# Will this change to a Trainium2 kernel pass its check?

The kernel runs 3 model parts in a row (pythia1b, helium, granmoe) on the 8 cores of one Trainium2 chip. It is written with Tile and Bass and kept as a source tree under src/, which a build step joins into one file. The check builds it, runs it in the instruction-level simulator with the race detector on, and compares the outputs with a reference. The source before the change passes.

## The change

~~~diff
--- a/src/common/banks.py
+++ b/src/common/banks.py
@@ -10,8 +10,14 @@
         self.ring = [Bank(nc, i) for i in range(8)]
         self.turn = 0
     def next(self, section):
-        bank = self.ring[self.turn % 8]
+        bank = self.ring[self.turn % len(self.ring)]
         self.turn += 1
         section.banks[bank.tensor.name] = bank
         return bank
+    def hold(self, section, n):
+        held = [self.next(section) for _ in range(n)]
+        self.ring, self.turn = [bank for bank in self.ring if bank not in held], 0
+        return held
+    def release(self, held):
+        self.ring, self.turn = self.ring + held, 0
 
--- a/src/granmoe/plan.py
+++ b/src/granmoe/plan.py
@@ -12,7 +12,7 @@
         self.angle_row = a("tail", 4992, "g_angle_row", [1, 64], BF, (0, 6))
         self.w_o = a("mlp", 36864, "g_w_o", [P, 1024], BF, (8, 10))
         self.keys = [a("hm", 3072 * j, f"g_keys{j}", [P, 24, 64], BF, (8, 9)) for j in range(3)]
-        self.v = [a("early", 20608 + 3072 * j, f"g_v{j}", [P, 24, 64], BF, (9, 10)) for j in range(3)]
+        self.v = [a("att", 5376 + 3072 * j, f"g_v{j}", [P, 24, 64], BF, (5, 10)) for j in range(3)]
         self.kt = a("early", 0, "g_kt", [P, PAIRS, KEYS], BF, (9, 10))
         self.y1 = a("small", 0, "g_y1", [P, K, ROWS], BF, (0, 11))
         self.sq = a("early", 14720, "g_sq", [P, K, ROWS], BF, (10, 10))
--- a/src/helium/config.py
+++ b/src/helium/config.py
@@ -1,6 +1,6 @@
 ROWS, K = 192, 16
 FF = [128] * 6 + [112]
-PARTS = [(0, 512), (512, 368)]
+UNITS = sum(FF)
 EPS = 1e-6
 LAST = slice(168, 192)
 
--- a/src/helium/gate.py
+++ b/src/helium/gate.py
@@ -1,46 +1,44 @@
 from src.common.names import ACT, ALU, P
 from src.common.order import wait
 from src.helium.config import FF, K, ROWS
-ORDER = [2 * r + j for j in range(2) for r in range(8)]
-def step(k, w, f, out, i):
-    nc, p, n, c = k.nc, k.he, FF[f], ORDER[i]
-    weights = w[f // 4][:, c, f % 4 * P:f % 4 * P + n]
-    return nc.tensor.matmul(out, lhsT=weights, rhs=p.h[c % 2][:, c // 2, :], start=i == 0, stop=i == K - 1)
-def products(k, s, f):
+LAST = 4
+def step(k, f, out, i):
     nc, p, n = k.nc, k.he, FF[f]
-    bank = k.banks.next(s)
-    wait(nc.tensor, bank.free)
-    outs = [bank.f[0:n, 0:ROWS], bank.f[0:n, ROWS:2 * ROWS]]
-    for w, out in zip((p.w_gate, p.w_up), outs):
-        for i in range(K):
-            inst = step(k, w, f, out, i)
-    done = k.pe.up(inst)
-    s.frees(done, p.w_gate[f // 4], p.w_up[f // 4], *p.h)
-    return (bank, bank), outs, done
-def first_products(k, s, gains):
+    j, r = divmod(i, 8)
+    for h, w in enumerate((p.w_gate, p.w_up)):
+        inst = nc.tensor.matmul(out[0:n, ROWS * h:ROWS * (h + 1)], lhsT=w[j][:, r, P * f:P * f + n], rhs=p.h[j][:, r, :], start=i + h == 0, stop=i == K - 1, skip_group_check=True)
+    return inst
+def products(k, s, gains, between):
     nc, p = k.nc, k.he
-    banks = [k.banks.next(s) for _ in range(2)]
+    banks = k.banks.hold(s, len(FF))
     wait(nc.tensor, *(bank.free for bank in banks))
-    outs = [bank.f[:, 0:ROWS] for bank in banks]
-    for i in range(K):
+    for i in range(K - LAST):
+        if i in between:
+            between[i](k.pe.up(inst))
         wait(nc.tensor, gains[i])
-        for w, out in zip((p.w_gate, p.w_up), outs):
-            inst = step(k, w, 0, out, i)
-    return banks, outs, k.pe.up(inst)
-def finish(k, s, f, banks, outs, done, root):
+        for f, bank in enumerate(banks):
+            inst = step(k, f, bank.f, i)
+    between[K - LAST](k.pe.up(inst))
+    wait(nc.tensor, *gains[K - LAST:])
+    marks = []
+    for f, bank in enumerate(banks):
+        for i in range(K - LAST, K):
+            inst = step(k, f, bank.f, i)
+        marks.append(k.pe.up(inst))
+    s.frees(marks[-1], *p.w_gate, *p.w_up, *p.h)
+    k.banks.release(banks)
+    return list(zip(banks, marks))
+def finish(k, s, f, bank, done, root):
     nc, p, n = k.nc, k.he, FF[f]
     g, u = p.g[f % 2], p.u[f % 2]
     wait(nc.vector, done, root, k.mark.get(("g", f % 2)))
-    banks[0].free = k.dve.up(nc.vector.tensor_tensor(out=g[0:n], in0=outs[0], in1=p.root[0:n], op=ALU.mult))
-    wait(nc.scalar, banks[0].free)
+    m = k.dve.up(nc.vector.tensor_tensor(out=g[0:n], in0=bank.f[0:n, 0:ROWS], in1=p.root[0:n], op=ALU.mult))
+    wait(nc.scalar, m)
     b = k.act.up(nc.scalar.activation(out=g[0:n], in_=g[0:n], func=ACT.Silu))
-    banks[1].free = k.dve.up(nc.vector.tensor_tensor(out=u[0:n], in0=outs[1], in1=p.root[0:n], op=ALU.mult))
-    wait(nc.vector, b, banks[1].free)
+    bank.free = k.dve.up(nc.vector.tensor_tensor(out=u[0:n], in0=bank.f[0:n, ROWS:2 * ROWS], in1=p.root[0:n], op=ALU.mult))
+    wait(nc.vector, b, bank.free)
     there = k.dve.up(nc.vector.tensor_tensor(out=p.hid[f][0:n], in0=g[0:n], in1=u[0:n], op=ALU.mult))
     k.mark["g", f % 2] = there
     s.frees(there, p.hid[f], g, u, p.root)
     s.frees(b, g)
-def tiles(k, s, which, root):
-    for f in which:
-        finish(k, s, f, *products(k, s, f), root)
 
--- a/src/helium/load.py
+++ b/src/helium/load.py
@@ -1,14 +1,9 @@
 from src.common.names import P
-from src.helium.config import PARTS
 def tiles(ap):
     return ap.rearrange("(k p) n -> p k n", p=P)
-def gate_up(k, part):
-    first, n = PARTS[part]
-    loads = []
-    for t, name in ((k.he.w_gate[part], "helium_w_gate"), (k.he.w_up[part], "helium_w_up")):
-        src = tiles(k.ins[name][:, first:first + n])
-        loads += [(t, t[:, c:c + 8, :], src[:, c:c + 8, :]) for c in (0, 8)]
-    return loads
+def gate_up(k, j):
+    both = ((k.he.w_gate[j], "helium_w_gate"), (k.he.w_up[j], "helium_w_up"))
+    return [(t, t[:, r:r + 4, :], k.ins[name][:, :].rearrange("(r j p) n -> j p r n", j=2, p=P)[j, :, r:r + 4, :]) for r in (0, 4) for t, name in both]
 def down(k):
     p, w = k.he, k.ins["helium_w_down"]
     loads = [(p.w_down[i], p.w_down[i][:], tiles(w[256 * i:256 * i + 256, :])) for i in range(3)]
--- a/src/helium/plan.py
+++ b/src/helium/plan.py
@@ -1,20 +1,20 @@
 from src.common.names import BF, F32, P
-from src.helium.config import FF, K, PARTS, ROWS
+from src.helium.config import FF, ROWS, UNITS
 class Plan:
     def __init__(self, k):
         a = k.arena.place
-        self.w_gate = [a("early", at, f"w_gate{i}", [P, K, PARTS[i][1]], BF, (3, 8)) for i, at in enumerate((0, 32768))]
-        self.w_up = [a("early", at, f"h_w_up{i}", [P, K, PARTS[i][1]], BF, (3, 8)) for i, at in enumerate((16384, 44544))]
+        self.w_gate = [a("early", 28160 * j, f"w_gate{j}", [P, 8, UNITS], BF, (3, 8)) for j in range(2)]
+        self.w_up = [a("early", 28160 * j + 14080, f"h_w_up{j}", [P, 8, UNITS], BF, (3, 8)) for j in range(2)]
         self.w_down = [a("mlp", 8192 * (1 + i), f"h_w_down{i}", [P, 2, 2048], BF, (8, 9)) for i in range(3)]
         self.w_down.append(a("mlp", 32768, "h_w_down3", [P, 1, 2048], BF, (8, 9)))
         self.g = [a("early", 56320 + 768 * i, f"g{i}", [P, ROWS], F32, (8, 8)) for i in range(2)]
         self.u = [a("early", 57856 + 768 * i, f"u{i}", [P, ROWS], F32, (8, 8)) for i in range(2)]
         self.root = a("early", 59392, "root", [P, ROWS], F32, (8, 8))
-        self.sq = [a("att", 11520 + 1536 * i, f"sq{i}", [P, 4, ROWS], BF, (8, 8)) for i in range(2)]
-        self.acc = [a("part", 0 + 1536 * i, f"h_acc{i}", [P, 2, ROWS], F32, (8, 8)) for i in range(2)]
+        self.sq = [a("hm", 9216 + 1536 * i, f"sq{i}", [P, 4, ROWS], BF, (8, 8)) for i in range(2)]
+        self.acc = [a("small", at, f"h_acc{i}", [P, 2, ROWS], F32, (8, 8)) for i, at in enumerate((9472, 1408))]
         self.sums = a("small", 11008, "h_sums", [P, ROWS], BF, (8, 8))
         self.seen = a("small", 9472, "h_seen", [1, 16], BF, (10, 10))
-        self.h = [a("att", 5376 + 3072 * j, f"h{j}", [P, 8, ROWS], BF, (8, 8)) for j in range(2)]
+        self.h = [a("part", 3072 * j, f"h{j}", [P, 8, ROWS], BF, (8, 8)) for j in range(2)]
         self.hid = [a("hid", 384 * f, f"h_hid{f}", [P, ROWS], BF, (8, 9)) for f in range(len(FF))]
         self.part = [a("part", 6144 + 3072 * j, f"h_part{j}", [P, 8, ROWS], BF, (9, 10)) for j in range(2)]
         self.recv = [a("late", 3072 * j, f"h_recv{j}", [P, 8, ROWS], BF, (9, 11)) for j in range(2)]
--- a/src/pythia1b/plan.py
+++ b/src/pythia1b/plan.py
@@ -42,7 +42,7 @@
         self.pt = [a("att", 3840, "pt_early", [P, 2, HALF], BF, (4, 4)), a("att", 13056, "pt_late", [P, 3, HALF], BF, (4, 4))]
         self.mix = [a("att", 1536, "mix_early", [P, 2, HALF], BF, (4, 10)), a("att", 4608, "mix_late", [P, 2, HALF], BF, (4, 5))]
         self.hid = [[a("hid", 3072 * (1 - h) + 384 * f, f"hid{h}{f}", [P, HALF], BF, (4, 5) if h else (6, 10)) for f in range(FF_TILES)] for h in range(2)]
-        self.part = [[a("part", 3072 * j, f"part{h}{j}", [P, 8, HALF], BF, (5, 6) if h else (10, 11)) for j in range(2)] for h in range(2)]
+        self.part = [[a("part", 3072 * j, f"part{h}{j}", [P, 8, HALF], BF, (5, 6) if h else (9, 11)) for j in range(2)] for h in range(2)]
         self.recv = [None, [a("late", 3072 * j, f"recv1{j}", [P, 8, HALF], BF, (0, 6)) for j in range(2)]]
         self.recv[0] = [a(*at, f"recv0{j}", [P, 8, HALF], BF, life) for j, (at, life) in enumerate(((("att", 2304), (7, 11)), (("mlp", 24576), (10, 11))))]
         self.y = [a("late", 6144 + 3072 * j, f"y{j}", [P, 8, HALF], BF, (0, 10)) for j in range(2)]
--- a/src/schedule.py
+++ b/src/schedule.py
@@ -51,7 +51,7 @@
 def attention_and_late_rows(k):
     p = k.py
     with Section(k) as s:
-        k.stream.run(s, helium_load.gate_up(k, 0) + granmoe_load.projections(k))
+        k.stream.run(s, helium_load.gate_up(k, 0))
         rest = scores.emit(k, s)
         up.tiles(k, s, LATE, (0,))
         project.turn_values(k, s)
@@ -68,6 +68,7 @@
         up.tiles(k, s, LATE, (6, 7))
         s.frees(k.mark["scores"], p.q, p.k)
     with Section(k) as s:
+        k.stream.run(s, granmoe_load.cache(k, "v") + granmoe_load.projections(k))
         tables.residual(k, s)
         rotation.spread(k, s)
     rotation.emit(k)
@@ -83,53 +84,53 @@
         up.tiles(k, s, EARLY, (0,))
         wait(k.nc.vector, k.mark["hid", EARLY, 0])
         fold.tile_on_dve(k, s, LATE, 0)
-        up.tiles(k, s, EARLY, (1, 2))
+        up.tiles(k, s, EARLY, (1, 2, 3))
         fold.tile_on_dve(k, s, LATE, 1)
-        up.tiles(k, s, EARLY, (3, 4))
+        up.tiles(k, s, EARLY, (4,))
     for j in range(2):
         k.x.gather_tiles(p.y[j][:], p.own[LATE][j][:])
 def helium(k):
-    p = k.py
+    nc, p = k.nc, k.py
     with Section(k) as s:
         last = [(f, *up.product(k, s, EARLY, f)) for f in (5, 6, 7)]
         up.finish(k, s, EARLY, *last[0])
-        wait(k.nc.sync, last[-1][-1])
-        k.stream.run(s, helium_load.gate_up(k, 1))
         gains = helium_norm.gains(k, s, 0)
         for one in last[1:]:
             up.finish(k, s, EARLY, *one)
-        k.nc.scalar.preload_act_table(ACT.Sqrt)
         gains += helium_norm.gains(k, s, 1)
+        nc.scalar.preload_act_table(ACT.Sqrt)
+        wait(nc.scalar, last[-1][-1])
         total = helium_norm.squares(k, s)
-        first = [gate.first_products(k, s, gains), *(gate.products(k, s, f) for f in (1, 2))]
-        rows.turn(k, s, p.own[LATE], (0, 1), p.rows[LATE], p.rows[LATE][:, :, 0])
-        root = helium_norm.root(k, s, total)
-        for f, made in enumerate(first):
-            gate.finish(k, s, f, *made, root)
-        gate.tiles(k, s, (3,), root)
-        k.stream.run(s, helium_load.down(k) + granmoe_load.output(k) + granmoe_load.cache(k, "k"))
+        roots = []
+        made = gate.products(k, s, gains, {
+            3: lambda mark: odd_weights(k, s, mark),
+            9: lambda _: rows.turn(k, s, p.own[LATE], (0, 1), p.rows[LATE], p.rows[LATE][:, :, 0]),
+            12: lambda _: roots.append(helium_norm.root(k, s, total)),
+        })
+        for f, (bank, done) in enumerate(made):
+            gate.finish(k, s, f, bank, done, roots[0])
     rows.send(k, p.late_rows, p.rows[LATE])
     with Section(k) as s:
-        gate.tiles(k, s, (4, 5, 6), root)
         keys.pad(k, s)
-        k.stream.run(s, granmoe_load.cache(k, "v"))
-    with Section(k) as s:
         down.tiles(k, s, EARLY, EVEN[:4])
         helium_down.tiles(k, s, range(8))
     k.x.scatter_parts(k.he.recv[0][:], k.he.part[0][:])
     with Section(k) as s:
         helium_down.tiles(k, s, range(8, 16))
         output.zeros(k, s)
+def odd_weights(k, s, mark):
+    wait(k.nc.sync, mark)
+    k.stream.run(s, helium_load.gate_up(k, 1) + helium_load.down(k) + granmoe_load.output(k) + granmoe_load.cache(k, "k"))
 def granmoe(k):
     p, he = k.py, k.he
     with Section(k) as s:
-        down.tiles(k, s, EARLY, EVEN[4:6])
+        down.tiles(k, s, EARLY, EVEN[4:5])
         helium_fold.tile(k, s, 0)
     k.x.send(k.gr.y1[:], he.own[0][:, LAST], repeat="R p t -> S p R t")
     k.x.scatter_parts(he.recv[1][:], he.part[1][:])
     with Section(k) as s:
         k.nc.scalar.preload_act_table(ACT.Sqrt)
-        down.tiles(k, s, EARLY, EVEN[6:])
+        down.tiles(k, s, EARLY, EVEN[5:])
         down.tiles(k, s, EARLY, ODD[:2])
         h, squared = granmoe_norm.rows(k, s)
         root = granmoe_norm.root(k, s, squared)
@@ -138,15 +139,15 @@
     with Section(k) as s:
         down.tiles(k, s, EARLY, ODD[2:3])
         new, _ = granmoe_project.turn(k, s, there)
+        down.tiles(k, s, EARLY, ODD[3:4])
         folded = helium_fold.tile_on_dve(k, s, 1)
-        down.tiles(k, s, EARLY, ODD[3:4])
+        down.tiles(k, s, EARLY, ODD[4:])
+        helium_fold.arrived(k, s)
+    k.x.scatter_parts(p.recv[EARLY][1][:], p.part[EARLY][1][:])
+    with Section(k) as s:
         rows.turn(k, s, he.own, (0, 1), he.rows, he.rows[:, :, :, 0], folded)
-        helium_fold.arrived(k, s)
+        folded = fold.tile(k, s, EARLY, 0)
     rows.send_tiles(k, he.rows)
-    with Section(k) as s:
-        down.tiles(k, s, EARLY, ODD[4:])
-        folded = fold.tile_on_dve(k, s, EARLY, 0)
-    k.x.scatter_parts(p.recv[EARLY][1][:], p.part[EARLY][1][:])
     with Section(k) as s:
         turned = keys.pairs(k, s, range(12))
         wait(k.nc.sync, turned[5])
@@ -168,7 +169,7 @@
 def ends(k):
     p = k.py
     with Section(k) as s:
-        warm.fill(k, s, 20)
+        warm.fill(k, s, 34)
         output.finish(k, s)
     k.nc.scalar.dma_start(out=k.outs[2][:, :], in_=k.gr.rows[:])
     rows.store(k, [ENG.SP], [(k.nc.sync, k.he.rows[:].rearrange("p t j r f -> p t (j r f)"), k.outs[1][:, :]),
~~~

## Review

The diff changes several functions of src/schedule.py: it moves stream.run calls, adds odd_weights, and lets one Section span the gate products. In which Sections and in what order do the loads, gate products, sends and scatters stand in the unchanged file around the helium hunk?

~~~text
$ cat -n src/schedule.py | sed -n '44,123p'
44	    with Section(k) as s:
45	        for name, marks in zip(("w_k", "w_q", "w_v"), (k.stream.run(s, w) for w in load.projections(k))):
46	            for i, mark in enumerate(marks):
47	                k.mark[name, i] = mark
48	        k.stream.run(s, load.weights(k))
49	        vectors, more = norm.emit(k, s)
50	        project.emit(k, s, vectors, more)
51	def attention_and_late_rows(k):
52	    p = k.py
53	    with Section(k) as s:
54	        k.stream.run(s, helium_load.gate_up(k, 0) + granmoe_load.projections(k))
55	        rest = scores.emit(k, s)
56	        up.tiles(k, s, LATE, (0,))
57	        project.turn_values(k, s)
58	        for one in rest:
59	            scores.divide(k, s, *one)
60	        up.tiles(k, s, LATE, (1, 2))
61	        mix.turn(k, s, LATE)
62	        up.tiles(k, s, LATE, (3,))
63	        mix.values(k, s, LATE)
64	        up.tiles(k, s, LATE, (4,))
65	        mix.turn(k, s, EARLY)
66	        up.tiles(k, s, LATE, (5,))
67	        mix.values(k, s, EARLY)
68	        up.tiles(k, s, LATE, (6, 7))
69	        s.frees(k.mark["scores"], p.q, p.k)
70	    with Section(k) as s:
71	        tables.residual(k, s)
72	        rotation.spread(k, s)
73	    rotation.emit(k)
74	    with Section(k) as s:
75	        down.tiles(k, s, LATE, EVEN)
76	    k.x.scatter_parts(p.recv[LATE][0][:], p.part[LATE][0][:])
77	    with Section(k) as s:
78	        down.tiles(k, s, LATE, ODD)
79	    k.x.scatter_parts(p.recv[LATE][1][:], p.part[LATE][1][:])
80	def late_exchange(k):
81	    p = k.py
82	    with Section(k) as s:
83	        up.tiles(k, s, EARLY, (0,))
84	        wait(k.nc.vector, k.mark["hid", EARLY, 0])
85	        fold.tile_on_dve(k, s, LATE, 0)
86	        up.tiles(k, s, EARLY, (1, 2))
87	        fold.tile_on_dve(k, s, LATE, 1)
88	        up.tiles(k, s, EARLY, (3, 4))
89	    for j in range(2):
90	        k.x.gather_tiles(p.y[j][:], p.own[LATE][j][:])
91	def helium(k):
92	    p = k.py
93	    with Section(k) as s:
94	        last = [(f, *up.product(k, s, EARLY, f)) for f in (5, 6, 7)]
95	        up.finish(k, s, EARLY, *last[0])
96	        wait(k.nc.sync, last[-1][-1])
97	        k.stream.run(s, helium_load.gate_up(k, 1))
98	        gains = helium_norm.gains(k, s, 0)
99	        for one in last[1:]:
100	            up.finish(k, s, EARLY, *one)
101	        k.nc.scalar.preload_act_table(ACT.Sqrt)
102	        gains += helium_norm.gains(k, s, 1)
103	        total = helium_norm.squares(k, s)
104	        first = [gate.first_products(k, s, gains), *(gate.products(k, s, f) for f in (1, 2))]
105	        rows.turn(k, s, p.own[LATE], (0, 1), p.rows[LATE], p.rows[LATE][:, :, 0])
106	        root = helium_norm.root(k, s, total)
107	        for f, made in enumerate(first):
108	            gate.finish(k, s, f, *made, root)
109	        gate.tiles(k, s, (3,), root)
110	        k.stream.run(s, helium_load.down(k) + granmoe_load.output(k) + granmoe_load.cache(k, "k"))
111	    rows.send(k, p.late_rows, p.rows[LATE])
112	    with Section(k) as s:
113	        gate.tiles(k, s, (4, 5, 6), root)
114	        keys.pad(k, s)
115	        k.stream.run(s, granmoe_load.cache(k, "v"))
116	    with Section(k) as s:
117	        down.tiles(k, s, EARLY, EVEN[:4])
118	        helium_down.tiles(k, s, range(8))
119	    k.x.scatter_parts(k.he.recv[0][:], k.he.part[0][:])
120	    with Section(k) as s:
121	        helium_down.tiles(k, s, range(8, 16))
122	        output.zeros(k, s)
123	def granmoe(k):
~~~

The printed Sections show that up.product for tiles 5 to 7, then sync wait, then gate_up(k, 1) stood at lines 94-97, and that stream.run is called with k.stream. Where are the stream, Section, frees, wait and place machinery defined?

~~~text
$ grep -rnE '^class |def (run|frees|wait|place|up|wait_.*|next|__enter__|__exit__|gains|squares|root|turn|pad|cache|projections|output|zeros)\(' src
src/schedule.py:16:def run(tc, ins, outs):
src/common/arena.py:15:class Arena:
src/common/arena.py:28:    def place(self, region, at, name, shape, dtype, phases):
src/common/banks.py:2:class Bank:
src/common/banks.py:8:class Banks:
src/common/banks.py:12:    def next(self, section):
src/common/stream.py:3:class Stream:
src/common/stream.py:22:    def run(self, s, loads):
src/common/order.py:1:class Count:
src/common/order.py:7:    def up(self, inst, after=None, by=1):
src/common/order.py:19:def wait(engine, *marks):
src/common/order.py:25:class Section:
src/common/order.py:28:    def __enter__(self):
src/common/order.py:37:    def frees(self, mark, *tensors):
src/common/order.py:43:    def __exit__(self, *exc):
src/common/setup.py:5:def place(k):
src/common/rows.py:4:def turn(k, s, own, which, rows, out, *marks):
src/common/vectors.py:6:class Vectors:
src/common/vectors.py:23:    def turn(self, s, landed=None):
src/common/exchange.py:6:class Exchange:
src/common/kernel.py:6:class Kernel:
src/pythia1b/mix.py:4:def turn(k, s, half):
src/pythia1b/norm.py:18:def turn(k, s, i, h, reader):
src/pythia1b/norm.py:44:def root(k, s, first, last):
src/pythia1b/plan.py:3:class Plan:
src/pythia1b/load.py:21:def projections(k):
src/pythia1b/rotary.py:8:def turn(k, s, t, there, swap, angles):
src/granmoe/mix.py:6:def turn(k, s, there):
src/granmoe/norm.py:12:def root(k, s, squared):
src/granmoe/output.py:5:def zeros(k, s):
src/granmoe/project.py:16:def turn(k, s, there):
src/granmoe/plan.py:3:class Plan:
src/granmoe/load.py:8:def projections(k):
src/granmoe/load.py:13:def cache(k, which):
src/granmoe/load.py:17:def output(k):
src/granmoe/keys.py:17:def pad(k, s):
src/build.py:43:class Module:
src/build.py:181:    def place(name):
src/helium/norm.py:5:def gains(k, s, j):
src/helium/norm.py:10:def squares(k, s):
(42 lines in all)
~~~

The list puts Count, wait and Section in src/common/order.py and Stream.run in src/common/stream.py; Arena.place is in src/common/arena.py. What does Section do on entry and exit with freed tensors and banks, and how does wait compute its counts?

~~~text
$ cat -n src/common/order.py | sed -n '1,65p'
1	class Count:
2	    def __init__(self, tc, name):
3	        self.name, self.sem = name, tc.alloc_semaphore(name)
4	        self.n = 0
5	        self.entry = 0
6	        self.seen = {}
7	    def up(self, inst, after=None, by=1):
8	        if after is not None and after[1] > after[0].entry:
9	            inst.wait_op(after[0].sem, after[1] - after[0].entry, "sem-ge")
10	        inst.then_inc(self.sem, by)
11	        self.n += by
12	        return self, self.n
13	def flat(marks):
14	    for mark in marks:
15	        if isinstance(mark, list):
16	            yield from flat(mark)
17	        elif mark is not None:
18	            yield mark
19	def wait(engine, *marks):
20	    for mark in flat(marks):
21	        count, value = mark
22	        if value > count.entry and value > count.seen.get(engine, 0):
23	            engine.wait_ge(count.sem, value - count.entry)
24	            count.seen[engine] = value
25	class Section:
26	    def __init__(self, k):
27	        self.k, self.done, self.last, self.constants = k, {}, {}, {}
28	    def __enter__(self):
29	        for count in self.k.counts:
30	            count.entry = count.n
31	            count.seen = {}
32	        self.guard = self.k.tc.tile_critical(done=self.done)
33	        self.guard.__enter__()
34	        self.banks = {}
35	        self.k.section = self
36	        return self
37	    def frees(self, mark, *tensors):
38	        count, value = mark
39	        assert value > count.entry, "a mark from before this section"
40	        for t in tensors:
41	            before = self.last.get((t.name, count.name))
42	            self.last[t.name, count.name] = (count, max(value, before[1] if before else 0), t)
43	    def __exit__(self, *exc):
44	        if exc[0] is None:
45	            for bank in self.banks.values():
46	                for mark in flat([bank.free]):
47	                    if mark[1] > mark[0].entry:
48	                        self.frees(mark, bank.tensor)
49	            for count, value, t in self.last.values():
50	                self.done.setdefault((count.sem, value - count.entry), []).append(t[:])
51	            for count in self.k.counts:
52	                if count.n > count.entry:
53	                    self.done.setdefault((count.sem, count.n - count.entry), [])
54	            if self.done:
55	                self.done[next(iter(self.done))].extend(t[:] for t in self.constants.values())
56	            self.k.section = None
57	        return self.guard.__exit__(*exc)
~~~

The search placed Stream at line 3 and its run method at line 22 of src/common/stream.py, which the diff calls with more loads at once through odd_weights. On which queue does a load go, which semaphore marks it, and what waits before a slot is used again?

~~~text
$ cat -n src/common/stream.py | sed -n '1,50p'
1	from src.common.order import Count, wait
2	LANES = 8
3	class Stream:
4	    def __init__(self, k):
5	        self.nc = k.nc
6	        self.lanes = [Count(k.tc, f"lane{i}") for i in range(LANES)]
7	        self.last = [None] * LANES
8	        self.turn = 0
9	    def load(self, s, tensor, dst, src, queue=None):
10	        i = self.turn % LANES
11	        self.turn += 1
12	        queue = queue or self.nc.sync
13	        wait(queue, self.last[i])
14	        self.last[i] = self.lanes[i].up(queue.dma_start(out=dst, in_=src), by=16)
15	        s.frees(self.last[i], tensor)
16	        return self.last[i]
17	    def batch(self, s, count, loads, queue):
18	        for _, dst, src in loads:
19	            mark = count.up(queue.dma_start(out=dst, in_=src), by=16)
20	        s.frees(mark, *(tensor for tensor, _, _ in loads))
21	        return mark
22	    def run(self, s, loads):
23	        return [self.load(s, tensor, dst, src) for tensor, dst, src in loads]
~~~

Stream.run waits for the previous load on the same lane, lines 9-16 of stream.py; wait drops marks older than the Section, line 22 of order.py. The hazards of the diff are v in att, sq in hm, h_acc in small, h in part, weights in early; a one-bank ring during products; start flags; odd_weights blocking sync. Which tiles lie in those regions and in which phases?

~~~text
$ grep -rnE '(a|place)\(("(att|hm|small|part|early)"|\*)' src
src/common/vectors.py:13:        self.rows = place("part" if self.quad else "const", 0 if self.quad else at, "rows_" + set_name, shape, BF, (0, 1))
src/pythia1b/plan.py:6:        self.w_k = a("early", 0, "w_k", [P, K, 256], BF, (0, 2))
src/pythia1b/plan.py:7:        self.w_q = a("early", 8192, "w_q", [P, K, 256], BF, (0, 2))
src/pythia1b/plan.py:8:        self.w_v = a("early", 16384, "w_v", [P, K, 256], BF, (0, 2))
src/pythia1b/plan.py:9:        self.x = [a("early", 24576 + 4096 * i, f"x{i}", [P, 2048], BF, (0, 1)) for i in range(3)]
src/pythia1b/plan.py:10:        self.xt = a("early", 36864, "xt", [P, K, ROWS], BF, (1, 2))
src/pythia1b/plan.py:11:        self.ha = a("early", 49152, "ha", [P, K, ROWS + 2], BF, (1, 2))
src/pythia1b/plan.py:12:        self.hm = a("hm", 0, "hm", [P, K, ROWS + 2], BF, (1, 6))
src/pythia1b/plan.py:16:        self.stats = a("att", 14208, "stats", [P, 2, 4, 6], F32, (1, 2))
src/pythia1b/plan.py:17:        self.sums = a("att", 14400, "sums", [P, 2], F32, (1, 2))
src/pythia1b/plan.py:18:        self.junk = a("att", 5376, "junk", [P, 2048], BF, (1, 1))
src/pythia1b/plan.py:19:        self.mv = a("att", 14496, "mv", [P, 2, 3], F32, (1, 2))
src/pythia1b/plan.py:20:        self.var = a("att", 14528, "var", [P, 2, 2], F32, (1, 2))
src/pythia1b/plan.py:21:        self.split = a("att", 14560, "split", [P, 2, 2, 3], BF, (1, 2))
src/pythia1b/plan.py:22:        self.mean = a("part", 6144, "mean_bc", [P, ROWS], F32, (2, 8))
src/pythia1b/plan.py:23:        self.root = a("part", 7680, "root_bc", [P, ROWS], F32, (2, 8))
src/pythia1b/plan.py:24:        self.tmp = [a("part", 9216 + 1536 * i, f"tmp{i}", [P, ROWS], F32, (2, 2)) for i in range(2)]
src/pythia1b/plan.py:25:        self.pre = [a("part", 9216 + 768 * i, f"pre{i}", [P, HALF], F32, (3, 8)) for i in range(4)]
src/pythia1b/plan.py:30:        self.xc = a("att", 2304, "xc", [P, 3, 256], BF, (1, 6))
src/pythia1b/plan.py:31:        self.angle_rows = a("att", 1536, "angle_rows", [Q, 2, P], BF, (0, 1))
src/pythia1b/plan.py:32:        self.angles = a("part", 2048, "angles", [Q, 4, 4, 32], BF, (0, 2))
src/pythia1b/plan.py:33:        self.xct = a("att", 0, "xct", [P, 2, ROWS], BF, (0, 11))
src/pythia1b/plan.py:34:        self.cos = a("att", 3840, "cos", [64, ROWS], BF, (0, 2))
src/pythia1b/plan.py:35:        self.sin = a("att", 4608, "sin", [64, ROWS], BF, (0, 2))
src/pythia1b/plan.py:36:        self.k = a("att", 5376, "k", [P, 2, ROWS], BF, (2, 4))
src/pythia1b/plan.py:37:        self.q = a("att", 6912, "q", [P, 2, ROWS], BF, (2, 4))
src/pythia1b/plan.py:38:        self.v = a("att", 8448, "v", [P, 3, 256], BF, (2, 4))
src/pythia1b/plan.py:39:        self.vt = a("part", 0, "vt", [P, 2, ROWS], BF, (2, 4))
src/pythia1b/plan.py:40:        self.turn = a("att", 9984, "turn", [64, 2, ROWS], F32, (2, 2))
src/pythia1b/plan.py:41:        self.p = [a("att", 9984 + 768 * i, f"p{i}", [Q, ROWS], BF, (3, 4)) for i in range(4)]
src/pythia1b/plan.py:42:        self.pt = [a("att", 3840, "pt_early", [P, 2, HALF], BF, (4, 4)), a("att", 13056, "pt_late", [P, 3, HALF], BF, (4, 4))]
src/pythia1b/plan.py:43:        self.mix = [a("att", 1536, "mix_early", [P, 2, HALF], BF, (4, 10)), a("att", 4608, "mix_late", [P, 2, HALF], BF, (4, 5))]
src/pythia1b/plan.py:45:        self.part = [[a("part", 3072 * j, f"part{h}{j}", [P, 8, HALF], BF, (5, 6) if h else (10, 11)) for j in range(2)] for h in range(2)]
src/pythia1b/plan.py:47:        self.recv[0] = [a(*at, f"recv0{j}", [P, 8, HALF], BF, life) for j, (at, life) in enumerate(((("att", 2304), (7, 11)), (("mlp", 24576), (10, 11))))]
src/pythia1b/plan.py:49:        self.own = [[a("small", 6144 + 768 * (1 - h) + 384 * j, f"own{h}{j}", [P, HALF], BF, (5, 11)) for j in range(2)] for h in range(2)]
src/pythia1b/plan.py:51:        self.acc = [a("early", 29824, "acc0", [P, 4, HALF], F32, (10, 10)), a("early", 56320, "acc1", [P, 4, HALF], F32, (6, 6))]
src/pythia1b/plan.py:52:        self.rows = [[a("mlp", 16384 + 4096 * j, f"rows0{j}", [Q, 2, 8, P], BF, (10, 11)) for j in range(2)], a("small", 8448, "rows1", [Q, 2, 1, 256], BF, (6, 11))]
src/granmoe/plan.py:9:        self.sel = a("small", 384, "g_sel", [P, 2, P], BF, (0, 6))
src/granmoe/plan.py:10:        self.swp = a("small", 896, "g_swp", [P, 2, P], BF, (0, 6))
src/granmoe/plan.py:14:        self.keys = [a("hm", 3072 * j, f"g_keys{j}", [P, 24, 64], BF, (8, 9)) for j in range(3)]
(68 lines in all)
~~~

The list showed hm at hm offset 0 in phases 1 to 6, g_keys there in 8 to 9, and no other att tile above 5376 living past phase 4 in the 40 lines printed; 28 lines stayed hidden. Moving sq onto hm makes the engines in helium's norm decisive: which engine writes sq, acc, h, and which banks do squares and root take?

~~~text
$ cat -n src/helium/norm.py | sed -n '1,60p'
1	from src.common import rms, setup
2	from src.common.names import ACT, ALU
3	from src.common.order import wait
4	from src.helium.config import EPS, K, ROWS
5	def gains(k, s, j):
6	    nc, p = k.nc, k.he
7	    marks = [k.dve.up(nc.vector.tensor_scalar_mul(p.h[j][:, r, :], k.py.y[j][:, r, :], k.col("helium_g_m", 2 * r + j))) for r in range(8)]
8	    s.frees(marks[-1], k.py.y[j])
9	    return marks
10	def squares(k, s):
11	    nc, p = k.nc, k.he
12	    read, total = [None, None], None
13	    for c in range(4):
14	        j, r = divmod(4 * c, 8)
15	        sq, acc = p.sq[c % 2], p.acc[min(c, 1)]
16	        wait(nc.scalar, read[c % 2])
17	        there = k.act.up(nc.scalar.activation(out=sq[:], in_=k.py.y[j][:, r:r + 4, :], func=ACT.Square))
18	        s.frees(there, k.py.y[j])
19	        wait(nc.vector, there, total)
20	        read[c % 2] = total = k.dve.up(nc.vector.tensor_tensor(out=acc[:], in0=sq[:, 0:2, :], in1=sq[:, 2:4, :], op=ALU.add))
21	        if c:
22	            total = k.dve.up(nc.vector.tensor_tensor(out=p.acc[0][:], in0=p.acc[0][:], in1=acc[:], op=ALU.add), after=total)
23	    total = k.dve.up(nc.vector.tensor_tensor(out=p.sums[:], in0=p.acc[0][:, 0, :], in1=p.acc[0][:, 1, :], op=ALU.add), after=total)
24	    s.frees(total, *p.sq, *p.acc)
25	    return total
26	def root(k, s, total):
27	    p = k.he
28	    bank = k.banks.next(s)
29	    done = rms.add_squares(k, bank.f[:, 0:ROWS], [p.sums[:]], True, True, bank.free, total)
30	    s.frees(done, p.sums)
31	    there = rms.inverse_root(k, bank, done, bank.f[:, 0:ROWS], p.root[:], 128 * K, setup.eps_column(k, EPS), ACT.Silu)
32	    s.frees(there, p.root)
33	    return there
~~~

Norm shows sq written by the scalar engine after the added wait for the last up product, so hm is guarded; root takes one bank. New hazard from order.py and stream.py: step i=8 reads w_gate[1], loaded in the same Section, with no wait for run's marks. Does Tile order accesses inside tile_critical?

~~~text
$ grep -rnE 'tile_critical|[Cc]ritical section|race detect|[Uu]ninitiali[sz]ed|pending|zero region|has_written' docs
(library or docs, not printed)
~~~

The docs hits point to docs/trainium-docs/programming-models/02-tile.md lines 116-140 on critical sections: between the instructions of one body Tile puts no waits. Engine page 06, lines 154-155, makes h=1 at i=0 overwrite after h=0's start, which closes the flag question. With done=, what do engines wait for at entry, and are loads of the same body ever awaited implicitly?

~~~text
$ cat -n docs/trainium-docs/programming-models/02-tile.md | sed -n '116,176p'
(library or docs, not printed)
~~~

02-tile.md lines 118 and 151-170 say that with done= Tile and the kernel divide the ordering: Tile handles earlier work on the body's tensors and later use of listed tiles, and the kernel orders the body's own instructions against each other. Section is such a body, and odd_weights drops run's marks. Does any other line in src wait for a stream lane mark, so that a PE wait could still cover w_gate[1]?

~~~text
$ grep -rnE 'stream\b|lanes|k\.mark\["?w_|mark\[name|tile_critical|banks\.next.*range|wait\(.*tensor, .*(load|land|there)' src
src/schedule.py:37:        k.stream.batch(s, k.small[5], load.angles(k) + granmoe_load.angles(k), k.nc.scalar)
src/schedule.py:38:        k.stream.batch(s, k.small[0], k.vectors[0].loads(), k.nc.sync)
src/schedule.py:39:        k.stream.batch(s, k.small[1], k.vectors[1].loads(), k.nc.sync)
src/schedule.py:45:        for name, marks in zip(("w_k", "w_q", "w_v"), (k.stream.run(s, w) for w in load.projections(k))):
src/schedule.py:47:                k.mark[name, i] = mark
src/schedule.py:48:        k.stream.run(s, load.weights(k))
src/schedule.py:54:        k.stream.run(s, helium_load.gate_up(k, 0) + granmoe_load.projections(k))
src/schedule.py:97:        k.stream.run(s, helium_load.gate_up(k, 1))
src/schedule.py:110:        k.stream.run(s, helium_load.down(k) + granmoe_load.output(k) + granmoe_load.cache(k, "k"))
src/schedule.py:115:        k.stream.run(s, granmoe_load.cache(k, "v"))
src/common/stream.py:6:        self.lanes = [Count(k.tc, f"lane{i}") for i in range(LANES)]
src/common/stream.py:14:        self.last[i] = self.lanes[i].up(queue.dma_start(out=dst, in_=src), by=16)
src/common/order.py:32:        self.guard = self.k.tc.tile_critical(done=self.done)
src/common/kernel.py:5:from src.common.stream import Stream
src/common/kernel.py:12:        self.stream = Stream(self)
src/common/kernel.py:14:        self.counts = [self.pe, self.act, self.dve, self.pool, *self.small, *self.stream.lanes]
src/pythia1b/project.py:21:        wait(nc.tensor, marks and marks[c], k.mark[name, c // 4])
src/pythia1b/load.py:7:        k.mark["x", i] = k.stream.batch(s, k.small[2 + i], [(p.x[i], p.x[i][:], x[i * P:(i + 1) * P, :])], k.nc.scalar)
src/granmoe/mix.py:19:    wait(nc.tensor, bank.free, there, new)
src/granmoe/project.py:19:    wait(nc.tensor, bank.free, there)
src/granmoe/project.py:29:    new = k.stream.load(s, p.v[2], p.v[2][64:65, :, :], p.vn[:])
src/helium/gate.py:22:    banks = [k.banks.next(s) for _ in range(2)]
~~~

The shared ring holds a single bank while the seven gate banks are held, according to the diff of banks.py, and rows.turn runs at i=9 in that window. How many banks does rows.turn take at once?

~~~text
$ cat -n src/common/rows.py | sed -n '1,40p'
1	from src.common import evacuate, transpose
2	from src.common.names import P
3	Q = 96
4	def turn(k, s, own, which, rows, out, *marks):
5	    nc, n = k.nc, len(which)
6	    bank = k.banks.next(s)
7	    pairs = [(bank.b[0:Q, P * (n * t + i):P * (n * t + i + 1)], own[j][:, Q * t:Q * (t + 1)]) for t in range(2) for i, j in enumerate(which)]
8	    done = transpose.into(k, bank, pairs, P, *marks)
9	    src = bank.b[0:Q, 0:2 * P * n].rearrange("p (t j f) -> p t j f" if len(out.shape) == 4 else "p (t f) -> p t f", t=2, f=out.shape[-1])
10	    there = evacuate.copy(k, nc.vector, bank, done, out, src)
11	    s.frees(done, *(own[j] for j in which))
12	    s.frees(there, rows)
13	def send(k, dst, src):
14	    k.x.send_home(dst[:, :, :, :], lambda r: [(dst[:, t, r, :], src[:, t, 0, :]) for t in range(2)])
15	def send_tiles(k, rows):
16	    k.x.send_home(rows[:], lambda r: [(rows[:, t, j, r], rows[:, t, j, 0]) for t in range(2) for j in range(2)])
17	def store(k, engines, stores):
18	    for _ in k.x.at_home(*engines):
19	        for queue, rows, out in stores:
20	            if len(rows.shape) == 3 and len(out.shape) == 2:
21	                out = out.rearrange("(t p) n -> p t n", p=Q)
22	            queue.dma_start(out=out, in_=rows)
23	def halves(queues, tensors, out):
24	    tiles = out.rearrange("(t p) (r j f) -> t p r j f", p=Q, j=2, f=P)
25	    return [(queues[t], rows[:, t], tiles[t, :, :, j]) for j, rows in enumerate(tensors) for t in range(2)]
~~~

The grep shows pythia1b/project.py line 21 waiting on k.mark for w_k, w_q, w_v; no printed line waits for helium gate loads. Rows.turn takes one bank, so that ring of one looks sufficient there. Which granmoe tiles share small 1408 to 2944, hm 9216 to 12288 or the projections' memory?

~~~text
$ cat -n src/granmoe/plan.py | sed -n '1,50p'
1	from src.common.names import BF, F32, P
2	from src.granmoe.config import K, KEYS, PAIRS, ROWS
3	class Plan:
4	    def __init__(self, k):
5	        a = k.arena.place
6	        self.w_q = a("tail", 0, "g_w_q", [P, K, P], BF, (0, 10))
7	        self.w_kv = a("tail", 2048, "g_w_kv", [P, K, P], BF, (0, 10))
8	        self.rot = a("tail", 4096, "g_rot", [P, 3, P], BF, (0, 10))
9	        self.sel = a("small", 384, "g_sel", [P, 2, P], BF, (0, 6))
10	        self.swp = a("small", 896, "g_swp", [P, 2, P], BF, (0, 6))
11	        self.angles = a("tail", 4864, "g_angles", [P, 64], BF, (5, 6))
12	        self.angle_row = a("tail", 4992, "g_angle_row", [1, 64], BF, (0, 6))
13	        self.w_o = a("mlp", 36864, "g_w_o", [P, 1024], BF, (8, 10))
14	        self.keys = [a("hm", 3072 * j, f"g_keys{j}", [P, 24, 64], BF, (8, 9)) for j in range(3)]
15	        self.v = [a("early", 20608 + 3072 * j, f"g_v{j}", [P, 24, 64], BF, (9, 10)) for j in range(3)]
16	        self.kt = a("early", 0, "g_kt", [P, PAIRS, KEYS], BF, (9, 10))
17	        self.y1 = a("small", 0, "g_y1", [P, K, ROWS], BF, (0, 11))
18	        self.sq = a("early", 14720, "g_sq", [P, K, ROWS], BF, (10, 10))
19	        self.h = a("early", 15104, "g_h", [P, K, ROWS], BF, (10, 10))
20	        self.root = a("early", 15488, "g_root", [P, ROWS], F32, (10, 10))
21	        self.qkv = a("early", 15584, "g_qkv", [P, 2, ROWS], BF, (10, 10))
22	        self.qb = a("early", 15680, "g_qb", [P, PAIRS * 52], BF, (10, 10))
23	        self.vn = a("early", 16928, "g_vn", [ROWS, 64], BF, (10, 10))
24	        self.p = a("early", 17056, "g_p", [48, KEYS], BF, (10, 10))
25	        self.pt = a("early", 17728, "g_pt", [P, 3, 48], BF, (10, 10))
26	        self.mix = a("early", 18016, "g_mix", [P, ROWS], BF, (10, 10))
27	        self.y2 = a("early", 18112, "g_y2", [P, K, ROWS], BF, (11, 11))
28	        self.rows = a("early", 18496, "g_rows", [ROWS, 1024], BF, (11, 11))
29	        self.soft = a("early", 20544, "g_soft", [48, 4], F32, (10, 10))
30	        self.recv = a("small", 3072, "g_recv", [P, 8, 192], BF, (0, 11))
~~~

The diff moves several tiles to new offsets in small, hm, att and part, and Arena.place was found at line 28 of src/common/arena.py. Does place check region sizes and overlapping phases, and does it use alloc_sbuf_tensor_at with a distinct name, so that Tile treats shared bytes as aliases?

~~~text
$ cat -n src/common/arena.py | sed -n '1,60p'
1	from concourse import mybir
2	from src.common.names import BF, F32
3	REGIONS = {
4	    "const": 2752,
5	    "late": 12288,
6	    "small": 12064,
7	    "mlp": 73728,
8	    "early": 61504,
9	    "hm": 12352,
10	    "att": 14592,
11	    "hid": 6144,
12	    "part": 12288,
13	    "tail": 5120,
14	}
15	class Arena:
16	    def __init__(self, nc):
17	        self.nc = nc
18	        self.base, at = (nc.sbuf_base + 31) // 32 * 32, 0
19	        self.guard = nc.sbuf_tensor("arena", [128, sum(REGIONS.values())], mybir.dt.uint8)
20	        self.guard.__enter__()
21	        self.start = {}
22	        for name, size in REGIONS.items():
23	            self.start[name] = at
24	            at += size
25	        self.placed = []
26	    def close(self):
27	        self.guard.__exit__(None, None, None)
28	    def place(self, region, at, name, shape, dtype, phases):
29	        size = {BF: 2, F32: 4}[dtype]
30	        for n in shape[1:]:
31	            size *= n
32	        assert at % 32 == 0 and at + size <= REGIONS[region], (name, at, size, REGIONS[region])
33	        lo = self.start[region] + at
34	        for other, a, b, life in self.placed:
35	            if lo < b and a < lo + size:
36	                assert phases[0] > life[1] or life[0] > phases[1], f"{name} {phases} meets {other} {life}"
37	        self.placed.append((name, lo, lo + size, phases))
38	        return self.nc.alloc_sbuf_tensor_at(name, shape, dtype, offset=self.base + lo)
~~~

Arena.place, lines 28-38, checks sizes and phases and allocates by distinct names; the printed placements of sq, h_acc, g_v, h and the weights pass both checks. No line read holds a wait between the loads of w_gate[1] and h_w_up1 and gate step i=8. What does the check of the changed kernel report?

## Verdict

1. The change splits the gate weights by row-tile parity. odd_weights loads w_gate[1] and h_w_up1 in the same Section whose products reads them from i=8. The old code used that second part in the next Section (schedule.py 97, 113).
2. Section is tile_critical with done= (order.py 32). The Tile page says that Tile orders accesses at the edges of such a body and puts no waits between the body's own instructions. Earlier the edge guarded these reads.
3. Stream.run returns the DMA marks (stream.py 9-23). odd_weights drops them, and products waits for bank.free and for gains, which are DVE marks (helium/norm.py 7). Frees only records marks for the exit. The lane wait stands on sync. rows.turn comes at i=9, after the first read. By contrast, pythia1b/project.py 21 waits on its load marks.
4. The opposite order, the load after the last up product, is covered by the PE mark that sync waits for. The new scalar wait guards sq over hm.
5. Placements: g_v ends at 14592 in att, sq at 12288 in hm, h_acc1 at 2944 below g_recv at 3072; arena.py 32-36 accepts these. The start flag clears the bank's bits in the 32-partition quadrants its matmul writes, and h=1 writes the same partitions, so h=1 overwrites first.
6. rows.turn and root take one bank each, so one free bank likely suffices. The reordered collectives were not opened and stay open with smaller weight.
7. The heaviest risk likely fires: PE reads of w_gate[1] and h_w_up1 are unordered with their DMA writes.

Forecast: data race.

## The check

~~~text
tile_stack_pythia1b_helium_granmoe.py: 49 modules, 1501 lines
E   concourse.bass_interp.WorkerRaceCondition: Worker process crashed during simulation: 1 (exit code 1), 2 (exit code 1), 3 (exit code 1), 4 (exit code 1), 5 (exit code 1), 6 (exit code 1), 8 (exit code 1)
E   Worker 1 raised bass_rust.RaceCondition: Single-core race (core 0)
E   READ(timed_kernel/w_gate1_195) without proper synchronization with prior op WRITE(timed_kernel/w_gate1_195) that updates lane7 to 64, but this READ only waited on lane7 >= 48. The prior op is SDMA packets on HWDGE queue of SP (qSPDynamicHW) engines 0,1,2,3,4,5,6,7,8,9,10,11,12,13,14,15 (#43 on engine 0).
E   Prior Instruction I-1708 :  SP DMACopy wait:S[Pool_88]>=10 out=[dt.bfloat16@timed_kernel/w_gate1_195_set:[[7040, 128], [880, 4], [1, 880]]] in=[dt.bfloat16@helium_w_gate_set+112640:[[880, 128], [225280, 4], [1, 880]]] queue=qSPDynamicHW mode=Copy oob_is_err=True cce_op=AluOpType.bypass single_packet=False ant_dge_precooked=True  update:S[lane7]+=16 layer=timed_kernel
E   Current Instruction I-1795 :  PE Matmult wait:S[DMAHOSTGEN2_88]>=16 out=[dt.float32@bank4_set:[[512, 128], [1, 192]]] in=[dt.bfloat16@timed_kernel/h1_214_set:[[1536, 128], [1, 192]], dt.bfloat16@timed_kernel/w_gate1_195_set:[[7040, 128], [1, 128]]] start_tensor_calc=False stop_tensor_calc=False tile_size=(128, 128) tile_position=(0, 0)  layer=timed_kernel
E   Prior WRITE AP: PhysicalAccessPattern(ap=[[7040, 128], [880, 4], [1, 880]], offset=0, dtype=dt.bfloat16, dynamic_ap_info=None, memref='timed_kernel/w_gate1_195', memsetref='timed_kernel/w_gate1_195_set', shape_register=None, bass_ap=None)
E   Current READ AP: PhysicalAccessPattern(ap=[[7040, 128], [1, 128]], offset=0, dtype=dt.bfloat16, dynamic_ap_info=None, memref='timed_kernel/w_gate1_195', memsetref='timed_kernel/w_gate1_195_set', shape_register=None, bass_ap=None)
E   Shadow view of prior WRITE:1181
E   Shadow view of current READ:1223
E   Prior Instruction Traceback:
E     File "test_sim_stack_pythia1b_helium_granmoe.py", line 1161, in test_tile_stack_pythia1b_helium_granmoe
E       _rtest()
E     File "test_sim_stack_pythia1b_helium_granmoe.py", line 867, in test_tile_stack_pythia1b_helium_granmoe
E       _ret = tile_stack_pythia1b_helium_granmoe_kernel(tc, ins, outs)
E     File "src/main.py:15, in tile_stack_pythia1b_helium_granmoe_kernel
E       schedule__run(tc, ins, outs)
E     File "src/schedule.py:28, in schedule__run
E       schedule__helium(k)
E     File "src/schedule.py:105, in schedule__helium
E       made = helium_gate__products(k, s, gains, {
E     File "src/helium/gate.py:17, in helium_gate__products
E       between[i](k.pe.up(inst))
E     File "src/schedule.py:106, in <lambda>
E     File "src/schedule.py:123, in schedule__odd_weights
E       k.stream.run(s, helium_load__gate_up(k, 1) + helium_load__down(k) + granmoe_load__output(k) + granmoe_load__cache(k, "k"))
E     File "src/common/stream.py:23, in run
E       return [self.load(s, tensor, dst, src) for tensor, dst, src in loads]
E     File "src/common/stream.py:14, in load
E       self.last[i] = self.lanes[i].up(queue.dma_start(out=dst, in_=src), by=16)
E   Current Instruction Traceback:
E     File "test_sim_stack_pythia1b_helium_granmoe.py", line 1161, in test_tile_stack_pythia1b_helium_granmoe
E       _rtest()
E     File "test_sim_stack_pythia1b_helium_granmoe.py", line 867, in test_tile_stack_pythia1b_helium_granmoe
E       _ret = tile_stack_pythia1b_helium_granmoe_kernel(tc, ins, outs)
E     File "src/main.py:15, in tile_stack_pythia1b_helium_granmoe_kernel
E       schedule__run(tc, ins, outs)
E     File "src/schedule.py:28, in schedule__run
E       schedule__helium(k)
E     File "src/schedule.py:105, in schedule__helium
E       made = helium_gate__products(k, s, gains, {
...
E     File "src/helium/gate.py:9, in helium_gate__step
E       inst = nc.tensor.matmul(out[0:n, helium_config__ROWS * h:helium_config__ROWS * (h + 1)], lhsT=w[j][:, r, common_names__P * f:common_names__P * f + n], rhs=p.h[j][:, r, :], start=i + h == 0, stop=i == helium_config__K - 1, skip_group_check=True)
E   caused by RuntimeError: in instruction I-1795: OpDebugInfo(OpDebugInfoData { op_name: None, tensorizer_id: None, filename: Some("tile_stack_pythia1b_helium_granmoe.py"), lineno: Some(841), bass_funcname: Some("helium_gate__step"), kernel_name: Some("test_tile_stack_pythia1b_helium_granmoe:timed_kernel"), 
E   (The other workers' errors are in this exception's `raised`, and on stderr.)
1 failed
~~~

## Finding the cause

The run answered: a RaceCondition between the lane7 DMA write of w_gate1 from stream.py line 14 and the PE matmult from gate.py line 9, with the PE having waited for lane7 at 48 and the write reaching 64. Which worker and which tensor does check.log name?

~~~text
$ grep -rnE 'without proper synchronization|raised bass|uninitialized|conflicting' check.log
520:E   Worker 1 raised bass_rust.RaceCondition: Single-core race (core 0)
521:E   READ(timed_kernel/w_gate1_195) without proper synchronization with prior op WRITE(timed_kernel/w_gate1_195) that updates lane7 to 64, but this READ only waited on lane7 >= 48. The prior op is SDMA packets on HWDGE queue of SP (qSPDynamicHW) engines 0,1,2,3,4,5,6,7,8,9,10,11,12,13,14,15 (#43 on engine 0).
~~~

The diff and stream.py lines 22-23 show that run returns one mark per load in order, gate first and up second for each r block. Which keys does k.mark already hold, so that a new key for the odd weights meets none?

~~~text
$ grep -rnE '\bmark\[|mark\.get|self\.mark|k\.mark' src
src/schedule.py:40:        wait(k.nc.gpsimd, k.mark["x", 2])
src/schedule.py:47:                k.mark[name, i] = mark
src/schedule.py:69:        s.frees(k.mark["scores"], p.q, p.k)
src/schedule.py:85:        wait(k.nc.vector, k.mark["hid", EARLY, 0])
src/common/order.py:47:                    if mark[1] > mark[0].entry:
src/common/kernel.py:15:        self.mark = {}
src/pythia1b/down.py:13:    k.mark["down"] = there
src/pythia1b/mix.py:12:    done = transpose.into(k, bank, pairs, Q, k.mark["p", 2 * half], k.mark["p", 2 * half + 1])
src/pythia1b/mix.py:21:    k.mark["pt", half] = there
src/pythia1b/mix.py:27:        done = matmul.group(k, bank, bank.f[:, 0:HALF], pairs, k.mark["pt", half], k.mark["values"])
src/pythia1b/mix.py:29:    k.mark["mix", half] = there
src/pythia1b/norm.py:24:    k.mark["xt", i, h] = evacuate.copy(k, reader, bank, done, p.xt[:, 8 * h:8 * h + 8, i * P:(i + 1) * P], bank.b.rearrange("p (c t) -> p c t", c=8))
src/pythia1b/project.py:11:    wait(engine, *(k.mark["xt", i, c // 8] for i in range(3)))
src/pythia1b/project.py:21:        wait(nc.tensor, marks and marks[c], k.mark[name, c // 4])
src/pythia1b/project.py:29:    wait(nc.vector, done, k.mark.get(("tmp", slot % 2)))
src/pythia1b/project.py:34:    k.mark["tmp", slot % 2] = there
src/pythia1b/project.py:47:    k.mark["values"] = there
src/pythia1b/fold.py:8:    wait(k.nc.vector, k.mark.get("acc"))
src/pythia1b/fold.py:12:    k.mark["acc"] = there
src/pythia1b/up.py:22:    m = norm.centre(k, bank, done, HALF, columns(half), pre, kept[:, 0:1], m, k.mark.get(("pre", f % 4)))
src/pythia1b/up.py:25:    k.mark["hid", half, f] = k.mark["pre", f % 4] = there
src/pythia1b/scores.py:18:    k.mark["p", i] = there = softmax.divide(k, *powers_)
src/pythia1b/scores.py:22:    k.mark["scores"] = made[1][1]
src/pythia1b/load.py:7:        k.mark["x", i] = k.stream.batch(s, k.small[2 + i], [(p.x[i], p.x[i][:], x[i * P:(i + 1) * P, :])], k.nc.scalar)
src/pythia1b/rotary.py:11:    wait(nc.gpsimd, there, angles, k.mark.get("turned"))
src/pythia1b/rotary.py:13:    wait(nc.vector, swapped, angles, k.mark.get("turned"))
src/pythia1b/rotary.py:16:    k.mark["turned"] = k.pool.up(nc.gpsimd.tensor_tensor(out=t[0:TURNED, 0, :], in0=p.turn[:, 0, :], in1=p.turn[:, 1, :], op=ALU.add))
src/pythia1b/rotary.py:17:    return k.mark["turned"]
src/granmoe/output.py:6:    k.mark["qb0"] = k.dve.up(k.nc.vector.memset(k.gr.qb[:], 0.0))
src/granmoe/output.py:7:    s.frees(k.mark["qb0"], k.gr.qb)
src/granmoe/project.py:34:        wait(engine, done, k.mark["qb0"])
src/granmoe/scores.py:14:    k.mark["g_scores"] = done
src/helium/gate.py:34:    wait(nc.vector, done, root, k.mark.get(("g", f % 2)))
src/helium/gate.py:41:    k.mark["g", f % 2] = there
~~~

The diff writes gate_up as four loads, gate then up for r at 0, then gate then up for r at 4. How do these lines stand in src/helium/gate.py now, so that a wait can be placed at the first odd step?

~~~text
$ cat -n src/helium/gate.py | sed -n '1,45p'
1	from src.common.names import ACT, ALU, P
2	from src.common.order import wait
3	from src.helium.config import FF, K, ROWS
4	LAST = 4
5	def step(k, f, out, i):
6	    nc, p, n = k.nc, k.he, FF[f]
7	    j, r = divmod(i, 8)
8	    for h, w in enumerate((p.w_gate, p.w_up)):
9	        inst = nc.tensor.matmul(out[0:n, ROWS * h:ROWS * (h + 1)], lhsT=w[j][:, r, P * f:P * f + n], rhs=p.h[j][:, r, :], start=i + h == 0, stop=i == K - 1, skip_group_check=True)
10	    return inst
11	def products(k, s, gains, between):
12	    nc, p = k.nc, k.he
13	    banks = k.banks.hold(s, len(FF))
14	    wait(nc.tensor, *(bank.free for bank in banks))
15	    for i in range(K - LAST):
16	        if i in between:
17	            between[i](k.pe.up(inst))
18	        wait(nc.tensor, gains[i])
19	        for f, bank in enumerate(banks):
20	            inst = step(k, f, bank.f, i)
21	    between[K - LAST](k.pe.up(inst))
22	    wait(nc.tensor, *gains[K - LAST:])
23	    marks = []
24	    for f, bank in enumerate(banks):
25	        for i in range(K - LAST, K):
26	            inst = step(k, f, bank.f, i)
27	        marks.append(k.pe.up(inst))
28	    s.frees(marks[-1], *p.w_gate, *p.w_up, *p.h)
29	    k.banks.release(banks)
30	    return list(zip(banks, marks))
31	def finish(k, s, f, bank, done, root):
32	    nc, p, n = k.nc, k.he, FF[f]
33	    g, u = p.g[f % 2], p.u[f % 2]
34	    wait(nc.vector, done, root, k.mark.get(("g", f % 2)))
35	    m = k.dve.up(nc.vector.tensor_tensor(out=g[0:n], in0=bank.f[0:n, 0:ROWS], in1=p.root[0:n], op=ALU.mult))
36	    wait(nc.scalar, m)
37	    b = k.act.up(nc.scalar.activation(out=g[0:n], in_=g[0:n], func=ACT.Silu))
38	    bank.free = k.dve.up(nc.vector.tensor_tensor(out=u[0:n], in0=bank.f[0:n, ROWS:2 * ROWS], in1=p.root[0:n], op=ALU.mult))
39	    wait(nc.vector, b, bank.free)
40	    there = k.dve.up(nc.vector.tensor_tensor(out=p.hid[f][0:n], in0=g[0:n], in1=u[0:n], op=ALU.mult))
41	    k.mark["g", f % 2] = there
42	    s.frees(there, p.hid[f], g, u, p.root)
43	    s.frees(b, g)
~~~

Of the two lines printed from check.log, the one that names a tensor gives w_gate1, with lane7 at 64 after a wait at 48. The grep shows no k.mark key named odd, and gate.py lines 18 and 22 wait on gains alone. Does the kernel pass once PE waits for the four loads of the odd weights?

The message names a PE matmult of gate.py line 9 that reads w_gate1 while the SP DMA that stream.py line 14 issued for odd_weights writes it: the DMA takes lane7 to 64 and PE had waited only for 48. gate_up(k, 1) stood in helium's first Section before the change too; the change brought the products that read those weights into that Section. Section is a tile_critical body, so Tile adds no wait between its instructions; before the change, the next Section's edge ordered them. Stream.run returns a mark for each load, but odd_weights drops that list, and products waits for gains alone at lines 18 and 22. So at i=8, where divmod gives j=1, the first matmul has no order with the loads. The same holds for h_w_up1 and for r from 4 on.

~~~diff
--- a/src/helium/gate.py
+++ b/src/helium/gate.py
@@ -15,11 +15,11 @@
     for i in range(K - LAST):
         if i in between:
             between[i](k.pe.up(inst))
-        wait(nc.tensor, gains[i])
+        wait(nc.tensor, gains[i], k.mark["odd"][:2] if i > 7 else None)
         for f, bank in enumerate(banks):
             inst = step(k, f, bank.f, i)
     between[K - LAST](k.pe.up(inst))
-    wait(nc.tensor, *gains[K - LAST:])
+    wait(nc.tensor, *gains[K - LAST:], k.mark["odd"])
     marks = []
     for f, bank in enumerate(banks):
         for i in range(K - LAST, K):
--- a/src/schedule.py
+++ b/src/schedule.py
@@ -120,7 +120,7 @@
         output.zeros(k, s)
 def odd_weights(k, s, mark):
     wait(k.nc.sync, mark)
-    k.stream.run(s, helium_load.gate_up(k, 1) + helium_load.down(k) + granmoe_load.output(k) + granmoe_load.cache(k, "k"))
+    k.mark["odd"] = k.stream.run(s, helium_load.gate_up(k, 1) + helium_load.down(k) + granmoe_load.output(k) + granmoe_load.cache(k, "k"))[:4]
 def granmoe(k):
     p, he = k.py, k.he
     with Section(k) as s:
~~~

PE waits for the first gate and up loads before i=8 and for all four before i=12, so the race on w_gate1 should be gone and the check likely passes. The reordered scatters and sends of granmoe were not read, so a second fault there remains possible.

~~~text
tile_stack_pythia1b_helium_granmoe.py: 49 modules, 1501 lines
Relative error of output 0 in the simulator: 3.685e-03
Relative error of output 1 in the simulator: 4.546e-03
Relative error of output 2 in the simulator: 4.608e-03
1 passed
~~~

The fix was run again with one part left out at a time (lines of the changed kernel):
- src/helium/gate.py:18: needed; without it: E   concourse.bass_interp.WorkerRaceCondition: Worker process crashed during simulation: 1 (exit code 1), 2 (exit code 1), 3 (exit code 1), 5 (exit code 1), 6 (exit code 1), 7 (exit code 1)
- src/helium/gate.py:22: needed; without it: E   concourse.bass_interp.WorkerRaceCondition: Worker process crashed during simulation: 1 (exit code 1), 2 (exit code 1), 3 (exit code 1), 4 (exit code 1), 5 (exit code 1), 6 (exit code 1), 7 (exit c
- src/schedule.py:123: needed; without it: E   KeyError: 'odd'

## Why

In the changed src/schedule.py, odd_weights loads w_gate[1] and h_w_up1 in the Section whose gate matmuls read them from i=8, and drops the marks that Stream.run returns. A Section is a tile_critical body with done=; the kernel has to order such a body's own instructions against each other (02-tile.md). In src/helium/gate.py, products waited for bank.free and gains, not for a load mark. The check raised RaceCondition: PE's read of w_gate1 had waited for lane7 at 48, while the DMA took it to 64. Waiting for the four marks at lines 18 and 22 passed; without either line's change WorkerRaceCondition came back. Those two outputs name no tile, so h_w_up1 is not isolated. Here, second weight parts loaded and read in one Section raced without PE waits on their marks and passed with them; before the change they were read one Section later.

Read before the verdict: src/schedule.py:44-123, src/common/order.py:1-65, src/common/stream.py:1-50, src/helium/norm.py:1-60, docs/trainium-docs/programming-models/02-tile.md:116-176, src/common/rows.py:1-40, src/granmoe/plan.py:1-50, src/common/arena.py:1-60.
